# Will this change to a Trainium2 kernel pass its check?

The kernel runs 3 model parts in a row (pythia, gemma, granited) on the 8 cores of one Trainium2 chip. It is written with Tile and Bass and kept as a source tree under src/, which a build step joins into one file. The check builds it, runs it in the instruction-level simulator with the race detector on, and compares the outputs with a reference. The source before the change passes.

## The change

~~~diff
--- a/src/common/exchange.py
+++ b/src/common/exchange.py
@@ -77,10 +77,10 @@
                 self.cc.wait_inc(recv, arrivals(rank), acquire=[out])
         (end,) = ends
         self.exchange.sent.append((self, sent, end, source, key))
-    def to_pair(self, halves, mine):
+    def to_pair(self, halves, mine, key=None):
         self.send(lambda rank: [
             (peer, halves[:, rank % 2], mine) for peer in (rank & ~1, rank | 1)
-        ], DMA_ENGINES // 2, halves, mine, lambda rank: DMA_ENGINES)
+        ], DMA_ENGINES // 2, halves, mine, lambda rank: DMA_ENGINES, key)
     def take_own(self, out, source, parts, parts_of, key=None):
         self.send(lambda rank: [(rank, *part) for part in parts_of(rank)], 1, out, source, lambda rank: parts, key)
     def behind_arrival(self, reader):
--- a/src/gemma/layer.py
+++ b/src/gemma/layer.py
@@ -1,6 +1,7 @@
-from src.common.names import BF16, F32
+from src.common.names import BF16, F32, P
 from src.common.program import Layer
 from src.common.rows import RowLayout
+from src.gemma.config import NCH, TC
 from src.gemma.loads import all_loads
 from src.gemma.plan import SCRATCH, WINDOWS
 from src.gemma.tables import build_mask
@@ -28,5 +29,9 @@
     def build_early(self):
         self.open_window("pair")
         build_mask(self)
+        for name in ("ss_x", "r_x"):
+            self.t[name] = self.shelf("tables").tile(name, [P, NCH], F32)
         self.layout = RowLayout(self.nc, self.shelf("sums"), self.shelf("tables"), self.ident)
+    def place_tail(self):
+        self.tile("kv_mine", [P, NCH, 2, TC], BF16, "kv_mine")
 
--- a/src/gemma/plan.py
+++ b/src/gemma/plan.py
@@ -8,9 +8,9 @@
     "w_q": area(106.5, 9, "p_out", "g_k"),
     "w_o": area(115.5, 9, "p_out", "g_mid"),
     "rotary": area(124.5, 2, "p_out", "g_mid"),
-    "gain_row": area(152.5, 4.5, "p_out", "g_attn"),
+    "gain_row": area(152.5, 4.5, "p_out", "p_outb"),
     "gain_a": area(157, 4.5, "p_out", "g_k"),
-    "kv_all": area(161.5, 4, "p_out", "g_o"),
+    "kv_all": area(161.5, 4, "p_out", "g_mid"),
     "mask": area(165.5, 0.75, "p_out", "g_o"),
     "tables": area(166.25, 3.25, "p_out", "g_last"),
     "x_rows": area(169.5, 2.25, "p_out", "g_last"),
@@ -22,32 +22,32 @@
     "xT": area(57.5, 13.5, "g_attn", "g_k"),
     "qT": area(71, 2, "g_attn", "g_o"),
     "kT": area(73, 2, "g_attn", "g_o"),
-    "kv_mine": area(75, 2, "g_attn", "g_o"),
+    "kv_mine": area(55.5, 2, "p_tail", "g_o"),
     "h2T0": area(127.5, 4.5, "g_attn", "g_last"),
-    "h2T": area(132, 13.5, "g_attn", "r1e"),
+    "h2T": area(132, 13.5, "g_attn", "r1d"),
     "a_work": area(174.5, 14, "g_attn", "g_last"),
-    "q_work": area(193, 4, "g_attn", "g_o"),
-    "junk": area(147.5, 5, "g_attn", "g_j"),
+    "q_work": area(152.5, 4, "p_tail", "g_o"),
+    "junk": area(147.5, 5, "p_tail", "g_k"),
     "xT_first": area(188.5, 4.5, "p_out", "g_attn"),
     "small": area(198.5, 8.25, "g_attn", "r2e"),
     "w_gu1a": area(77.5, 15, "g_j", "r0e"),
     "w_gu1b": area(92.5, 4.5, "g_k", "r0e"),
     "w_gu1c": area(97, 7.5, "g_o", "r0e"),
-    "w_gu2a": area(57.5, 13.5, "g_o", "r1e"),
-    "w_gu2b": area(104.5, 10.5, "g_o", "r1e"),
-    "w_gu2c": area(147.5, 3, "g_o", "r1e"),
+    "w_gu2a": area(57.5, 13.5, "g_o", "r1d"),
+    "w_gu2b": area(104.5, 10.5, "g_o", "r1d"),
+    "w_gu2c": area(147.5, 3, "g_o", "r1d"),
     "act0": area(145.5, 1, "g_mid", "g_last"),
-    "act1": area(145.5, 1.5, "g_rows", "r1e"),
+    "act1": area(145.5, 1.5, "g_rows", "r1d"),
     "hid0": area(54.25, 2.25, "g_mid", "g_d3"),
     "hid1": area(47.5, 6.75, "g_rows", "r2e"),
-    "w_down00": area(150.5, 10.25, "g_o", "g_d0"),
+    "w_down00": area(150.5, 10.25, "g_mid", "g_d0"),
     "w_down01": area(115.5, 10.25, "g_late", "g_d1"),
     "w_down02": area(27, 10.25, "g_late", "g_d2"),
     "w_down03": area(37.25, 10.25, "g_last", "g_d3"),
     "w_down10": area(77.5, 10.25, "r1a", "r2e"),
-    "w_down11": area(57.5, 10.25, "r2a", "r2e"),
-    "w_down12": area(104.5, 10.25, "r2a", "r2e"),
-    "w_down13": area(132, 10.25, "r2a", "r2e"),
+    "w_down11": area(57.5, 10.25, "r1e", "r2e"),
+    "w_down12": area(104.5, 10.25, "r1e", "r2e"),
+    "w_down13": area(132, 10.25, "r1e", "r2e"),
     "recv0": area(188.5, 4.5, "g_last", "r0a"),
     "recv1": area(87.75, 4.5, "r1b", "r2e"),
     "recv2": area(92.25, 4.5, "r1b", "r2e"),
--- a/src/gemma/qkv.py
+++ b/src/gemma/qkv.py
@@ -33,7 +33,7 @@
     L.nc.scalar.activation(L.kv_mine[:, c], L.ps_kv[c][:], ACTF.Copy, scale=L.r_x[:, c : c + 1])
 def step_kvx(L, c):
     halves = L.kv_all[:, c].rearrange("p h m f -> p h (m f)")
-    L.pair.to_pair(halves, L.kv_mine[:, c].rearrange("p m f -> p (m f)"))
+    L.pair.to_pair(halves, L.kv_mine[:, c].rearrange("p m f -> p (m f)"), ("kv", c))
 def rotate(L, c, who, multiply):
     by = []
     for i, tag in enumerate(("by_cos", "by_sin")):
--- a/src/gemma/stage_attention.py
+++ b/src/gemma/stage_attention.py
@@ -16,28 +16,29 @@
     "rb": oproj.step_rb, "x1": oproj.step_x1, "yc": oproj.step_yc, "tz": oproj.step_tz, "rc": oproj.step_rc,
     "rd": oproj.step_rd, "h": oproj.step_h, "th2": oproj.step_th2, "he": oproj.step_he, "hx": oproj.step_hx,
     "w": up.step_w, "u": up.step_u, "g": up.step_g, "gm": up.step_gm,
-    "add_one_to_gains": add_one_to_gains, "take_x_rows": take_x_rows, "rows": lambda L: L.open_window("rows"),
+    "add_one_to_gains": add_one_to_gains, "xr": take_x_rows, "rows": lambda L: L.open_window("rows"),
 }
 STEPS = """
-sq0 rs0 rp0 kve0 kvx0 tx10 sq1 tx11 xe10 xe11 tx12 rs1
-xe12 rp1 k1 q0 v1 rq0 qa1 kve1 rk0 kvx1 take_x_rows rows sq2 tx20 tx21 xe20 tx22 enter_j q1 xe22 xe21 tq0 tk0 qe0 qa2 ke0
-rq1 s0 k2 th0 mm0 ex0 tx30 sq3 v2 pn0 rs2 xe30 rp2 tp0 tx31 q2 xe31 pe0 rs3 rk1 kve2 a0 tx32
-kvx2 me0 tq1 o00 qe1 o01 od00 o02 oc01 o03 od02 tk1 oc03 o04 ke1 o05 xe32 px00 rp3 o06 oc05 s1
-od06 o07 th1 od04 k3 oc07 mm1 px01 enter_k ex1 v3 pn1 rq2 qa3 kve3 kvx3 add_one_to_gains rk2 tq2 tp1 q3 pe1 qe2 tk2 a1
-ke2 rq3 me1 enter_o s2 o10 th2 o11 ap0 oc11 mm2 od10 ex2 tq3 o12 o13 ya0 od12 qe3 pn2 ts0 oc13 yg0 o14
-o15 ra0 tp2 rk3 rb0 oc15 o16 o17 warm5 px10 oc17 x10 pe2 tk3 od14 yc0 a2 od16 me2 tz0 ke3 px11 o20 rc0
-s3 rd0 od20 o21 o22 h0 oc21 o23 th3 o24 th20 mm3 o25 warm4 he0 od24 ex3 hx0 pn3 tp3 o26 pe3 od26 oc23
-o27 oc25 a3 oc27 warm4 ap1 me3 px21 o30 ya1 o31 oc31 ts1 o32 ra1 yg1 o33 rb1 od22 oc33 x11 px20 o34
-o35 od30 yc1 od32 tz1 px30 enter_mid w0 load_third rc1 rd1 h1 g0 oc35 th21 u0 he1 hx1 gm0 o36 od36 ap2 ya2 ts2 o37 ra2
-w1 rb2 oc37 od34 yg2 px31 x12 yc2 tz2 enter_late g1 u1 rc2 rd2 h2 gm1 w2 th22 g2 he2 hx2 u2 gm2 w3 g3 u3 gm3
-w4 g4 ap3 enter_last ya3 u4 gm4 ts3 ra3 yg3 rb3 x13 w5 g5 yc3 tz3 u5 gm5 rc3 rd3 h3 w6 g6 th23 he3 hx3 open_end u6 gm6
-early w7 g7 u7 gm7 w8 g8 u8 gm8
+rows tq0 qe0 rk0 tx10 xe10 tk0 ke0 tx11 s0 xe11 th0 tx12 mm0 xe12 ex0 xr0 xr1 xr2 pn0 tp0 pe0 k1 a0 me0
+o00 od00 o01 oc01 o02 od02 o03 oc03 px00 o04 od04 o05 oc05 o06 od06 o07 oc07 px01
+tx20 v1 xe20 kve1 kvx1 tx21 xe21 tx22 xe22 enter_j qa1 rs2 rp2 q1 sq3 rq1 k2 v2 xr3 kve2 kvx2 tx30 xe30 tx31 xe31
+rs3 rp3 rk1 tq1 qe1 tk1 ke1 ap0 ya0 yg0 s1 th1 tx32 xe32 enter_k mm1 ts0 ra0 rb0 ex1 qa2 x10 pn1 yc0 tp1 pe1 tz0
+rc0 rd0 a1 me1 q2 h0 rq2 th20 he0 hx0 add_one_to_gains
+k3 rk2 tk2 ke2 tq2 qe2 o10 od10 o11 oc11 s2 th2 o12 od12 o13 oc13 px10 mm2 v3 ex2 kve3 kvx3 o14 od14 o15 oc15 pn2
+o16 od16 o17 oc17 px11 tp2 pe2 qa3 a2 me2 q3 rq3 enter_o o20 od20 o21 oc21 tq3 qe3 o22 od22 o23 oc23 px20 rk3
+o24 od24 o25 oc25 tk3 ke3 o26 od26 o27 oc27 px21 s3 th3 mm3 ex3 pn3
+enter_mid w0 load_third g0 tp3 pe3 u0 gm0 a3 me3 ap1 ya1 yg1 w1 g1 ts1 ra1 rb1 x11 u1 gm1 yc1 tz1 rc1 rd1 h1
+o30 od30 o31 oc31 o32 od32 o33 oc33 px30 th21 he1 hx1 o34 od34 o35 oc35 o36 od36 o37 oc37 px31 w2 g2 u2 gm2
+ap2 ya2 yg2 enter_late ts2 ra2 rb2 x12 w3 g3 yc2 tz2 rc2 rd2 h2 u3 gm3 th22 he2 hx2 w4 g4 u4 gm4 ap3 enter_last ya3 yg3
+ts3 ra3 rb3 x13 w5 g5 yc3 tz3 rc3 rd3 h3 u5 gm5 th23 he3 hx3 open_end w6 g6 u6 gm6 early w7 g7 u7 gm7 w8 g8 u8 gm8
 """
 def enter_j(L):
-    L.exchange.settle_key("x_rows")
+    for c in range(3):
+        L.exchange.settle_key(("x_rows", c))
     L.arena.enter("g_j")
     L.loads.until("gate_up10")
 def enter_k(L):
+    L.exchange.settle_key(("x_rows", 3))
     L.arena.enter("g_k")
     L.loads.until("gate_up11")
 def enter_o(L):
@@ -50,6 +51,8 @@
     for key in ("gate_up22", "w_down00"):
         L.loads.until(key)
 def enter_mid(L):
+    for c in range(NCH):
+        L.exchange.settle_key(("kv", c))
     L.arena.enter("g_mid")
     L.hid = {0: L.place("hid0", [P, MJ, 1, TC], BF16)}
 def enter_late(L):
@@ -68,11 +71,11 @@
 def first_steps(L, y0):
     L.x = y0
     step = lambda do: lambda *numbers: do(L, *numbers)
-    return {name: step(TABLE[name]) for name in ("tx", "xe", "k", "v", "qa")}
+    steps = {name: step(TABLE[name]) for name in "tx xe sq rs rp k v kve kvx qa q rq".split()}
+    return {**steps, "exp": lambda: L.nc.scalar.preload_act_table_set("exp_and_others")}
 def run(L, others):
     alloc_rows(L)
     L.qT = L.place("qT", [P, 2, NCH, TC], BF16)
     L.kT = L.place("kT", [P, 2, NCH, TC], BF16)
-    L.kv_mine = L.place("kv_mine", [P, NCH, 2, TC], BF16)
     run_script(STEPS, {**TABLE, **others, "open_end": open_first}, L, nc=L.nc)
 
--- a/src/gemma/tables.py
+++ b/src/gemma/tables.py
@@ -14,15 +14,12 @@
     L.gain_a = L.place("gain_a", [P, KD, TC], BF16)
     L.nc.vector.tensor_scalar(L.gain_a[:], raw[:].unsqueeze(2).to_broadcast([P, KD, TC]), 1.0, None, ALU.add)
 def alloc_rows(L):
-    L.ss_x = L.small("ss_x", [P, NCH], F32)
-    L.r_x = L.small("r_x", [P, NCH], F32)
     L.gains = L.small("gains", [P, 3, DS], F32)
     L.x1 = L.small("x1", [P, NCH, DS], F32)
 def add_one_to_gains(L):
     L.nc.gpsimd.tensor_scalar(L.gains[:], L.gains_raw[:], 1.0, None, ALU.add)
-def take_x_rows(L):
-    for c in range(NCH):
-        L.x.own_rows(L.pair, L.x_rows[:, c, :], c, DS, "x_rows")
+def take_x_rows(L, c):
+    L.x.own_rows(L.pair, L.x_rows[:, c, :], c, DS, ("x_rows", c))
 def rotary(L, i, c):
     return L.rotary[0][:, i, 0, :] if c == 0 else L.rotary[1][:, i, c - 1, :]
 
--- a/src/granited/stage_decoder.py
+++ b/src/granited/stage_decoder.py
@@ -14,13 +14,13 @@
 )
 ORDERS = (
     "kv q score r0b open0 L2 soft V20 turn mix r0c L1 tanh V21 M2 U30 U31 G3 V30 input out "
-    "r0d L9 V31 M3 U40 U41 G4 V40 V41 M4 gate_up silu r0e L5 U50 U51 G5 V50 V51 M5 down send ahead "
-    "next0 next1 next2 next3 U60",
-    "r1a L5 kv q score r1b W1 L3 O soft V60 turn mix r1c L2 tanh U61 G6 V61 M6 U70 U71 G7 out r1d L2 V70 V71 M7 U80 U81 G8 "
-    "gate_up silu r1e L4 V80 V81 M8 D10 D11 X10 down send ahead next0 next1 next2 next3 D20 D21 X20 D30 D31 X30",
-    "r2a open1 W1 L1 kv q score r2b W1 L1 soft D12 turn mix tanh D13 X11 D22 D23 X21 D32 D33 X31 r2c W1 L5 out "
-    "D14 D15 X12 D24 D25 X22 D34 D35 X32 D16 D17 X13 D26 D27 X23 r2d gate_up silu D36 D37 X33 S1 N1 F1 S2 N2 F2 "
-    "r2e down last S3 N3 F3 stores_behind Y1 Y2 Y3",
+    "r0d L9 V31 M3 U40 U41 G4 V40 V41 M4 gate_up silu r0e L5 U50 U51 G5 V50 V51 M5 U60 U61 G6 down send ahead "
+    "next0 next1 next2 next3 V60 V61 M6",
+    "r1a L5 kv q score r1b W1 L3 O soft U70 turn mix r1c L2 tanh U71 G7 V70 V71 M7 out r1d L2 U80 U81 G8 V80 V81 M8 "
+    "gate_up silu r1e L4 W1 D10 D11 X10 D20 D21 X20 D30 D31 X30 down send ahead next0 next1 next2 next3",
+    "r2a open1 W1 L1 kv q score r2b W1 L1 soft D12 turn mix tanh D13 X11 D22 D23 X21 D32 D33 X31 r2c L5 out "
+    "D14 D15 X12 D24 D25 X22 D34 D35 X32 r2d gate_up silu D16 D17 X13 D26 D27 X23 D36 D37 X33 S1 N1 F1 "
+    "r2e down last S2 N2 F2 S3 N3 F3 stores_behind Y1 Y2 Y3",
 )
 def begin(L, y):
     L.nc.scalar.preload_act_table_set(LN_EXP)
--- a/src/pythia/plan.py
+++ b/src/pythia/plan.py
@@ -18,16 +18,16 @@
     "mixt": area(185, 3, "p_attn", "p_outb"),
     "mix": area(188, 1.25, "p_attn", "p_up"),
     "tables": area(189.25, 3.75, "p_norm", "p_up"),
-    "small": area(193, 13.75, "p_norm", "p_outb"),
+    "small": area(193, 13.75, "p_norm", "p_tail"),
     "w_down0": area(0, 25, "p_up", "p_out"),
     "w_o0": area(25, 7.5, "p_up", "p_out"),
     "w_down1": area(32.5, 25, "p_up", "p_outb"),
     "w_o1": area(127.5, 7.5, "p_up", "p_outb"),
     "hid": area(142.5, 10, "p_up", "p_outb"),
-    "xbs": area(135, 5, "p_out", "p_outb"),
-    "xs": area(140, 2.5, "p_out", "p_outb"),
-    "got": area(57.5, 20, "p_out", "p_outb"),
-    "part": area(174.5, 7.5, "p_out", "p_outb"),
+    "xbs": area(135, 5, "p_out", "p_tail"),
+    "xs": area(140, 2.5, "p_out", "p_tail"),
+    "got": area(57.5, 20, "p_out", "p_tail"),
+    "part": area(174.5, 7.5, "p_out", "p_tail"),
     "warming": banks(7, 1, "p_norm"),
     "vectors": banks(0, 1, "p_norm"),
     "angles": banks(4, 1, "p_norm"),
@@ -38,7 +38,7 @@
     "scores": banks(0, 8, "p_attn", "p_up"),
     "mixed": banks(0, 3, "p_attn", "p_up"),
     "up": banks(0, 2, "p_up"),
-    "summed": banks(0, 8, "p_out", "p_outb"),
+    "summed": banks(0, 8, "p_out", "p_tail"),
 }
 SCORES, MIXED = (0, 1, 4, 4), (0, 0, 2, 2)
 SPLIT = D // 2
--- a/src/pythia/stage_out.py
+++ b/src/pythia/stage_out.py
@@ -7,7 +7,7 @@
 from src.pythia.plan import REGIONS, SPLIT
 SCRIPT = (
     "m0 s0 m1 s1 r0 g0 gain m2 s2 r1 g1 early m3 half s3 r2 g2 m4 load s4 r3 g3 m5 load s5 r4 g4 m6 s6 r5 g5 m7 s7 m8 s8 m9 s9 r6 g6 "
-    "tx00 tx01 xe00 xe01 tx02 xe02 k0 v0 qa0 r7 g7 r8 r9 g9"
+    "tail tx00 tx01 xe00 xe01 sq0 tx02 xe02 rs0 rp0 k0 v0 kve0 kvx0 sq1 exp qa0 q0 sq2 r7 g7 rq0 rs1 rp1 r8 r9 g9"
 )
 def load_residual(L):
     nc, ins = L.nc, L.ins
--- a/src/schedule.py
+++ b/src/schedule.py
@@ -10,7 +10,7 @@
 from src.pythia import stage_norm as pythia_norm
 from src.pythia import stage_out as pythia_out
 from src.pythia.plan import WINDOWS
-STAGES = "p_norm p_attn p_up p_out p_outb g_attn g_j g_k g_o g_mid g_late g_last g_d0 g_d1 g_d2 g_d3 g_rows".split()
+STAGES = "p_norm p_attn p_up p_out p_outb p_tail g_attn g_j g_k g_o g_mid g_late g_last g_d0 g_d1 g_d2 g_d3 g_rows".split()
 STAGES += [f"r{l}{part}" for l in range(3) for part in "abcde"]
 STAGES.insert(STAGES.index("r0b"), "r0s")
 SHARED = {
@@ -22,6 +22,9 @@
 def half(program, gemma):
     program.arena.enter("p_outb")
     gemma.loads.until("gate_up00")
+def tail(program, gemma):
+    program.arena.enter("p_tail")
+    gemma.place_tail()
 def run(program):
     enter = program.arena.enter
     pythia, gemma, granited = Layer(program, "pythia", WINDOWS), Gemma(program), Granited(program)
@@ -37,6 +40,7 @@
     pythia_out.run(pythia, {
         **gemma_attention.first_steps(gemma, pythia.y), "gain": lambda: spread_gain_a(gemma),
         "early": gemma.build_early, "half": lambda: half(program, gemma), "load": lambda: gemma.loads.some(1),
+        "tail": lambda: tail(program, gemma),
     })
     enter("g_attn")
     gemma_attention.run(gemma, {"early": lambda L: granited.load_early()})
~~~

## Review

The change adds a key to to_pair in src/common/exchange.py. Which semaphores does a send use, who waits on them, and what do sent entries and settle_key do?

~~~text
$ cat -n src/common/exchange.py | sed -n '1,80p'
1	from typing import NamedTuple
2	import concourse.bass as bass
3	from concourse.libnrt import PhysicalAddress, get_dma_mask_from_physical, logical_to_physical_core_id
4	from src.common.names import CORES, ENG, GROUP
5	from src.common.order import no_dep
6	GATHER = "R p f -> S p R f"
7	SCATTER = "R p S f -> S p R f"
8	RING = 64
9	IN_FLIGHT = 6
10	DMA_ENGINES = 16
11	class Spec(NamedTuple):
12	    buffers: dict
13	    arrivals: int
14	    counted: bool = False
15	    @property
16	    def slots(self):
17	        return self.arrivals + (IN_FLIGHT if self.counted else 0)
18	class Exchange:
19	    def __init__(self, tc):
20	        self.tc, self.nc = tc, tc.nc
21	        self.sent = []
22	        self.seen = []
23	        self.windows = 0
24	    def open(self, name, buffers, slots, counted=False):
25	        self.windows += 1
26	        return Window(self, name, buffers, slots, counted)
27	    def settle(self, left=0):
28	        while len(self.sent) > left:
29	            self.wait_sent(0)
30	    def settle_key(self, key):
31	        for i in reversed(range(len(self.sent))):
32	            if self.sent[i][4] == key:
33	                self.wait_sent(i)
34	    def wait_sent(self, i):
35	        window, slot, n, source, _ = self.sent.pop(i)
36	        window.cc.wait_inc(slot, n, acquire_for_writing=[source], block_collective=True)
37	        window.free_sent.append(slot)
38	class Window:
39	    def __init__(self, exchange, name, buffers, slots, counted):
40	        self.exchange, self.counted = exchange, counted
41	        every = [b[:] for b in buffers]
42	        sems = RING if exchange.windows == 1 else slots
43	        with exchange.tc.collective(replica_groups=GROUP, sems=sems, shared_outs=every, stream=name) as cc:
44	            cc.wait_entry_barrier(synchronizes=every)
45	        self.cc, self.free, self.free_sent = cc, list(cc.sems)[-slots:], []
46	    def slot(self):
47	        return self.free.pop(0)
48	    def sent_slot(self):
49	        if not self.counted:
50	            return None
51	        self.exchange.settle(IN_FLIGHT - 1)
52	        return self.free_sent.pop() if self.free_sent else self.slot()
53	    def gather(self, out, in_, pattern, key=None, **sizes):
54	        self._broadcast("repeat", out, in_, pattern, key, sizes)
55	    def scatter(self, out, in_, pattern, key=None, **sizes):
56	        self._broadcast("rearrange", out, in_, pattern, key, sizes)
57	    def _broadcast(self, form, out, in_, pattern, key, sizes):
58	        sent, recv = self.sent_slot(), self.slot()
59	        inc = self.cc.remote_dma_broadcast_einops(
60	            out, in_, remote_sem=recv, local_sem=sent, sizes=sizes or None, **{form: pattern}
61	        )
62	        self.exchange.seen.append(self.cc.wait_inc(recv, inc, acquire=[out]).ins)
63	        if self.counted:
64	            n = self.exchange.nc.gpsimd.remote_dma_broadcast_local_sem_inc
65	            self.exchange.sent.append((self, sent, n, in_, key))
66	        else:
67	            self.exchange.seen.append(self.cc.last_trigger.ins)
68	    def send(self, moves_of, engines, out, source, arrivals, key=None):
69	        sent, recv = self.sent_slot(), self.slot()
70	        ends = set()
71	        for arm in self.exchange.tc.SwitchCoreId([ENG.Pool], n=128):
72	            rank = arm.logical % CORES
73	            moves = moves_of(rank)
74	            self.cc.remote_dma_fused(transfers_to(arm, moves, recv.sem, engines), local_sem=sent)
75	            ends.add(len(moves) * engines)
76	            if arrivals(rank):
77	                self.cc.wait_inc(recv, arrivals(rank), acquire=[out])
78	        (end,) = ends
79	        self.exchange.sent.append((self, sent, end, source, key))
80	    def to_pair(self, halves, mine):
~~~

exchange.py lines 34 to 37: wait_sent waits for the local semaphore. In src/gemma/stage_attention.py, what is the old order of steps, and which enters and settles stand between them?

~~~text
$ cat -n src/gemma/stage_attention.py | sed -n '1,77p'
1	from src.common.names import BF16, P
2	from src.common.order import run_script
3	from src.gemma import attention, oproj, qkv
4	from src.gemma import stage_up as up
5	from src.gemma.config import MJ, NCH, TC
6	from src.gemma.stage_down import open_first
7	from src.gemma.tables import add_one_to_gains, alloc_rows, take_x_rows
8	TABLE = {
9	    "sq": qkv.step_sq, "rs": qkv.step_rs, "rp": qkv.step_rp, "tx": qkv.step_tx, "xe": qkv.step_xe, "k": qkv.step_k,
10	    "v": qkv.step_v, "kve": qkv.step_kve, "kvx": qkv.step_kvx, "rk": qkv.step_rk, "qa": qkv.step_qa,
11	    "q": qkv.step_q, "rq": qkv.step_rq, "tk": qkv.step_tk, "tq": qkv.step_tq, "ke": qkv.step_ke, "qe": qkv.step_qe,
12	    "s": attention.step_s, "th": attention.step_th, "mm": attention.step_mm, "ex": attention.step_ex,
13	    "pn": attention.step_pn, "tp": attention.step_tp, "pe": attention.step_pe, "a": attention.step_a,
14	    "me": attention.step_me, "o": oproj.step_o, "od": oproj.step_od, "oc": oproj.step_oc, "px": oproj.step_px,
15	    "ap": oproj.step_ap, "ya": oproj.step_ya, "yg": oproj.step_yg, "ts": oproj.step_ts, "ra": oproj.step_ra,
16	    "rb": oproj.step_rb, "x1": oproj.step_x1, "yc": oproj.step_yc, "tz": oproj.step_tz, "rc": oproj.step_rc,
17	    "rd": oproj.step_rd, "h": oproj.step_h, "th2": oproj.step_th2, "he": oproj.step_he, "hx": oproj.step_hx,
18	    "w": up.step_w, "u": up.step_u, "g": up.step_g, "gm": up.step_gm,
19	    "add_one_to_gains": add_one_to_gains, "take_x_rows": take_x_rows, "rows": lambda L: L.open_window("rows"),
20	}
21	STEPS = """
22	sq0 rs0 rp0 kve0 kvx0 tx10 sq1 tx11 xe10 xe11 tx12 rs1
23	xe12 rp1 k1 q0 v1 rq0 qa1 kve1 rk0 kvx1 take_x_rows rows sq2 tx20 tx21 xe20 tx22 enter_j q1 xe22 xe21 tq0 tk0 qe0 qa2 ke0
24	rq1 s0 k2 th0 mm0 ex0 tx30 sq3 v2 pn0 rs2 xe30 rp2 tp0 tx31 q2 xe31 pe0 rs3 rk1 kve2 a0 tx32
25	kvx2 me0 tq1 o00 qe1 o01 od00 o02 oc01 o03 od02 tk1 oc03 o04 ke1 o05 xe32 px00 rp3 o06 oc05 s1
26	od06 o07 th1 od04 k3 oc07 mm1 px01 enter_k ex1 v3 pn1 rq2 qa3 kve3 kvx3 add_one_to_gains rk2 tq2 tp1 q3 pe1 qe2 tk2 a1
27	ke2 rq3 me1 enter_o s2 o10 th2 o11 ap0 oc11 mm2 od10 ex2 tq3 o12 o13 ya0 od12 qe3 pn2 ts0 oc13 yg0 o14
28	o15 ra0 tp2 rk3 rb0 oc15 o16 o17 warm5 px10 oc17 x10 pe2 tk3 od14 yc0 a2 od16 me2 tz0 ke3 px11 o20 rc0
29	s3 rd0 od20 o21 o22 h0 oc21 o23 th3 o24 th20 mm3 o25 warm4 he0 od24 ex3 hx0 pn3 tp3 o26 pe3 od26 oc23
30	o27 oc25 a3 oc27 warm4 ap1 me3 px21 o30 ya1 o31 oc31 ts1 o32 ra1 yg1 o33 rb1 od22 oc33 x11 px20 o34
31	o35 od30 yc1 od32 tz1 px30 enter_mid w0 load_third rc1 rd1 h1 g0 oc35 th21 u0 he1 hx1 gm0 o36 od36 ap2 ya2 ts2 o37 ra2
32	w1 rb2 oc37 od34 yg2 px31 x12 yc2 tz2 enter_late g1 u1 rc2 rd2 h2 gm1 w2 th22 g2 he2 hx2 u2 gm2 w3 g3 u3 gm3
33	w4 g4 ap3 enter_last ya3 u4 gm4 ts3 ra3 yg3 rb3 x13 w5 g5 yc3 tz3 u5 gm5 rc3 rd3 h3 w6 g6 th23 he3 hx3 open_end u6 gm6
34	early w7 g7 u7 gm7 w8 g8 u8 gm8
35	"""
36	def enter_j(L):
37	    L.exchange.settle_key("x_rows")
38	    L.arena.enter("g_j")
39	    L.loads.until("gate_up10")
40	def enter_k(L):
41	    L.arena.enter("g_k")
42	    L.loads.until("gate_up11")
43	def enter_o(L):
44	    L.arena.enter("g_o")
45	    for key in ("gate_up12", "gate_up20"):
46	        L.loads.until(key)
47	def load_third(L):
48	    section = L.loads.until("gate_up21")
49	    L.stream.hold_section(section, L.h2_arrived, "leave the DMA engines to the exchanges of the first chunk")
50	    for key in ("gate_up22", "w_down00"):
51	        L.loads.until(key)
52	def enter_mid(L):
53	    L.arena.enter("g_mid")
54	    L.hid = {0: L.place("hid0", [P, MJ, 1, TC], BF16)}
55	def enter_late(L):
56	    L.arena.enter("g_late")
57	    for key in ("w_down01", "w_down02"):
58	        L.loads.until(key)
59	def enter_last(L):
60	    for c in (2, 3):
61	        L.exchange.settle_key(("part_o", c))
62	    L.arena.enter("g_last")
63	    L.loads.until("w_down03")
64	TABLE.update({
65	    "warm": lambda L, n: L.consts.warm_up(L.acc([P, 512]), n), "enter_j": enter_j, "enter_k": enter_k, "enter_o": enter_o, "enter_mid": enter_mid, "load_third": load_third, "enter_late": enter_late,
66	    "enter_last": enter_last,
67	})
68	def first_steps(L, y0):
69	    L.x = y0
70	    step = lambda do: lambda *numbers: do(L, *numbers)
71	    return {name: step(TABLE[name]) for name in ("tx", "xe", "k", "v", "qa")}
72	def run(L, others):
73	    alloc_rows(L)
74	    L.qT = L.place("qT", [P, 2, NCH, TC], BF16)
75	    L.kT = L.place("kT", [P, 2, NCH, TC], BF16)
76	    L.kv_mine = L.place("kv_mine", [P, NCH, 2, TC], BF16)
77	    run_script(STEPS, {**TABLE, **others, "open_end": open_first}, L, nc=L.nc)
~~~

The change moves kv_mine, ss_x and r_x and starts sq, rs, rp, kve, kvx and q steps within Pythia's last stage. In src/gemma/qkv.py, which tiles and engines does each of these steps use?

~~~text
$ cat -n src/gemma/qkv.py | sed -n '1,65p'
1	from src.common.attention import rotate as turn
2	from src.common.names import ACTF, ALU, BF16, F32, P
3	from src.common.norms import inverse_root_pool, mean_plus_eps, square_sum
4	from src.common.pe import accumulate, transposes
5	from src.gemma.config import D, EPS, KD, TC
6	from src.gemma.tables import rotary
7	def step_sq(L, c):
8	    junk = L.scratch("junk", [P, D], BF16)
9	    square_sum(L.nc, junk[:], L.x.tiles[c][:, 0:D], L.ss_x[:, c : c + 1])
10	def step_rs(L, c):
11	    mean_plus_eps(L.nc, L.r_x[:, c : c + 1], L.ss_x[:, c : c + 1], D, EPS)
12	def step_rp(L, c):
13	    r = L.r_x[:, c : c + 1]
14	    inverse_root_pool(L.nc, r, r, L.consts.columns[-0.5][:])
15	def step_tx(L, c, g):
16	    tp = L.ps_x[c, g] = L.turned([P, 6, TC])
17	    x = L.x.tiles[c][:, 0:D].rearrange("t (p k) -> t k p", k=KD)
18	    transposes(L.nc, [(tp[:, i, :], x[:, 6 * g + i, :]) for i in range(6)], L.ident[:])
19	def step_xe(L, c, g):
20	    if c not in L.xT:
21	        L.xT[c] = L.place("xT", [P, KD, TC], BF16, bufs=3) if c else L.place("xT_first", [P, KD, TC], BF16)
22	    ks = slice(6 * g, 6 * g + 6)
23	    L.nc.vector.tensor_tensor(L.xT[c][:, ks, :], L.ps_x[c, g][:], L.gain_a[:, ks, :], ALU.mult)
24	def project(L, ps, c, w, first=0, end=KD):
25	    pairs = [(L.xT[c][:, k, :], w[k]) for k in range(first, end)]
26	    accumulate(L.nc, ps, pairs, start=(first == 0), stop=(end == KD))
27	def step_k(L, c):
28	    L.ps_kv[c] = L.acc([P, 2, P])
29	    project(L, L.ps_kv[c][:, 0, :], c, L.w_k)
30	def step_v(L, c):
31	    project(L, L.ps_kv[c][:, 1, :], c, L.w_v)
32	def step_kve(L, c):
33	    L.nc.scalar.activation(L.kv_mine[:, c], L.ps_kv[c][:], ACTF.Copy, scale=L.r_x[:, c : c + 1])
34	def step_kvx(L, c):
35	    halves = L.kv_all[:, c].rearrange("p h m f -> p h (m f)")
36	    L.pair.to_pair(halves, L.kv_mine[:, c].rearrange("p m f -> p (m f)"))
37	def rotate(L, c, who, multiply):
38	    by = []
39	    for i, tag in enumerate(("by_cos", "by_sin")):
40	        by.append(L.scratch(tag, [P, 2, P], F32))
41	        multiply(by[i][:], rotary(L, i, c).unsqueeze(1).to_broadcast([P, 2, P]))
42	    rot = L.rotated[who, c] = L.scratch("rotated", [P, 2, P], BF16)
43	    turn(L.nc, *([t[:, half] for half in range(2)] for t in (rot, *by)))
44	def step_rk(L, c):
45	    rotate(L, c, "k", lambda out, table: L.nc.vector.tensor_tensor(
46	        out, L.kv_all[:, c, :, 0, :], table, ALU.mult))
47	def step_qa(L, c):
48	    L.ps_q[c] = L.acc([P, 2, P])
49	    project(L, L.ps_q[c][:], c, L.w_q, end=KD // 2)
50	def step_q(L, c):
51	    project(L, L.ps_q[c][:], c, L.w_q, first=KD // 2)
52	def step_rq(L, c):
53	    rotate(L, c, "q", lambda out, table: L.nc.vector.scalar_tensor_tensor(
54	        out, L.ps_q[c][:], L.r_x[:, c : c + 1], table, ALU.mult, ALU.mult))
55	def transpose_rotated(L, c, who):
56	    tp = L.ps_rot[who, c] = L.turned([P, 2, TC])
57	    transposes(L.nc, [(tp[:, half, :], L.rotated[who, c][:, half, :]) for half in range(2)], L.ident[:])
58	def step_tk(L, c):
59	    transpose_rotated(L, c, "k")
60	def step_tq(L, c):
61	    transpose_rotated(L, c, "q")
62	def step_ke(L, c):
63	    L.nc.vector.tensor_copy(L.kT[:, :, c, :], L.ps_rot["k", c][:])
64	def step_qe(L, c):
65	    L.nc.scalar.copy(L.qT[:, :, c, :], L.ps_rot["q", c][:])
~~~

The change moves Gemma steps into Pythia's last script. In src/pythia/stage_out.py, what do the m steps do?

~~~text
$ cat -n src/pythia/stage_out.py | sed -n '1,49p'
1	import concourse.bass as bass
2	from src.common.columns import Columns
3	from src.common.handover import Output
4	from src.common.names import ALU, BF16, CORES, F32, P
5	from src.common.pe import accumulate
6	from src.pythia.config import D, HW, MIX_TILES, NT
7	from src.pythia.plan import REGIONS, SPLIT
8	SCRIPT = (
9	    "m0 s0 m1 s1 r0 g0 gain m2 s2 r1 g1 early m3 half s3 r2 g2 m4 load s4 r3 g3 m5 load s5 r4 g4 m6 s6 r5 g5 m7 s7 m8 s8 m9 s9 r6 g6 "
10	    "tx00 tx01 xe00 xe01 tx02 xe02 k0 v0 qa0 r7 g7 r8 r9 g9"
11	)
12	def load_residual(L):
13	    nc, ins = L.nc, L.ins
14	    pid = L.program.rank_on("sync")
15	    x = ins["x"][:, :].rearrange("(t p) f -> p t f", p=P)
16	    xs = L.tile("xs", [P, NT, HW], BF16, "xs")
17	    bs = L.small("bs", [P, 2, HW], BF16)
18	    xbs = L.tile("xbs", [P, NT, HW], F32, "xbs")
19	    bias = L.small("bias_s", [P, HW], F32)
20	    for tiles in (slice(0, NT - 1), slice(NT - 1, NT)):
21	        for _, f0, split in [region for region in REGIONS if region[0] == tiles.start]:
22	            c, at = sum(split), f0 // CORES
23	            cols = bass.ds(pid * c + f0, c)
24	            L.stream.load(nc.sync, xs[:, tiles, at : at + c], x[:, tiles, cols])
25	            for n, name in enumerate(("b_o", "b_down")):
26	                L.stream.load(nc.sync, bs[:, n, at : at + c], ins[name][cols].partition_broadcast(P))
27	        nc.gpsimd.tensor_tensor(out=bias[:], in0=bs[:, 0, :], in1=bs[:, 1, :], op=ALU.add)
28	        for t in range(NT)[tiles]:
29	            nc.gpsimd.tensor_tensor(out=xbs[:, t, :], in0=xs[:, t, :], in1=bias[:], op=ALU.add)
30	def begin(L):
31	    L.y = Output.place(L, [f"y0{i}" for i in range(NT)], [P, D])
32	    L.open_window("out_window", *L.y.tiles)
33	    L.columns = Columns(L, L.out_window, REGIONS, L.got, L.xbs, L.y, late=3, by_all=2)
34	    L.next_bank = 2
35	def run(L, others):
36	    L.columns.run(SCRIPT, lambda chunk: chunk_matmuls(L, chunk), others)
37	def chunk_matmuls(L, chunk):
38	    r = chunk.region
39	    tok, half = slice(r.i * P, (r.i + 1) * P), r.f0 // SPLIT
40	    part, w_o, w_down = chunk.place_part(), L.w_o[half], L.w_down[half]
41	    w = max(w for w in range(1, 513) if chunk.width % w == 0)
42	    for f in range(0, chunk.width, w):
43	        ps = L.bank("summed", (P, w), n=L.next_bank % 8)
44	        L.next_bank += 1
45	        of = lambda rows: chunk.of_weight(rows, half * SPLIT, f, w)
46	        pairs = [(L.mixt[0 : r1 - r0, j, tok], of(w_o[0 : r1 - r0, j, :])) for j, (r0, r1) in enumerate(MIX_TILES)]
47	        pairs += [(hid[:, m_, tok], of(w_down[m])) for m, (hid, m_) in enumerate(L.hid)]
48	        accumulate(L.nc, ps[:], pairs)
49	        L.nc.scalar.copy(part[:, f : f + w], ps[:])
~~~

Pythia's stage_out.py lines 37 to 49 show that m steps read mixt, w_o, hid and w_down, and the copies go to scalar. In src/common/columns.py, what do the r and g steps read and write?

~~~text
$ cat -n src/common/columns.py | sed -n '1,71p'
1	from src.common.exchange import GATHER, SCATTER
2	from src.common.names import ALU, BF16, CORES, F32, P
3	from src.common.order import run_script
4	from src.common.sums import add_on_dve, add_on_pe
5	class Columns:
6	    def __init__(self, layer, window, plan, got, residual, output, late, by_all):
7	        self.L, self.window, self.got, self.residual, self.output = layer, window, got, residual, output
8	        widths = [c for _, _, split in plan for c in split]
9	        self.pitch = 2 * CORES * max(widths)
10	        self.rooms = [max(widths[n::2]) for n in range(2)]
11	        self.chunks = []
12	        for n, (i, f0, split) in enumerate(plan):
13	            region = Region(self, i, f0, sum(split) * CORES, n >= len(plan) - by_all)
14	            for k, c in enumerate(split):
15	                count = len(self.chunks)
16	                self.chunks.append(Chunk(region, count, sum(split[:k]), c, count >= len(widths) - late))
17	    @staticmethod
18	    def arrivals(plan):
19	        return sum(1 + len(split) for _, _, split in plan)
20	    def run(self, script, matmuls, others):
21	        run_script(script, {
22	            "m": lambda k: matmuls(self.chunks[k]),
23	            "s": lambda k: self.chunks[k].scatter(),
24	            "r": lambda k: self.chunks[k].reduce(),
25	            "g": lambda k: self.chunks[k].region.gather(),
26	            **others,
27	        })
28	class Region:
29	    def __init__(self, columns, i, f0, width, by_all):
30	        self.columns, self.i, self.f0, self.width, self.by_all = columns, i, f0, width, by_all
31	        self.c, self.slot = width // CORES, f0 // CORES
32	        self.got, self.every = columns.got[:, i, f0 : f0 + width], columns.output.tiles[i][:, f0 : f0 + width]
33	        self.mine = None
34	    def gather(self):
35	        columns, c = self.columns, self.c
36	        columns.window.gather(self.every.rearrange("p (r c) -> p r c", c=c), self.mine[:, 0:c], GATHER)
37	        where = slice(self.i * P, (self.i + 1) * P), slice(self.f0, self.f0 + self.width)
38	        columns.window.behind_arrival(columns.output.store(where, self.every, self.by_all))
39	class Chunk:
40	    def __init__(self, region, n, at, c, late):
41	        self.region, self.n, self.at, self.c, self.late = region, n, at, c, late
42	        self.width = c * CORES
43	        self.got = region.got[:, at * CORES : at * CORES + self.width].rearrange("p (r c) -> p r c", c=c)
44	    def of_weight(self, w, first, f, width):
45	        r = self.region
46	        f0 = r.f0 - first
47	        if self.c == r.c:
48	            return w[:, f0 + f : f0 + f + width]
49	        ranks = slice(f // self.c, (f + width) // self.c)
50	        return w[:, f0 : f0 + r.width].rearrange("p (r c) -> p r c", c=r.c)[:, ranks, self.at : self.at + self.c]
51	    def place_part(self):
52	        columns = self.region.columns
53	        self.part = columns.L.place("part", [P, self.width], BF16, self.n % 3 * columns.pitch)
54	        return self.part
55	    def scatter(self):
56	        src = self.part[:].rearrange("p (s c) -> p s c", c=self.c)
57	        self.region.columns.window.scatter(self.got, src, SCATTER)
58	    def reduce(self):
59	        r, columns, c = self.region, self.region.columns, self.c
60	        L, nc = columns.L, columns.L.nc
61	        if self.late:
62	            total = L.bank("summed", (P, c), n=6 + self.n % 2)[:]
63	            add_on_pe(nc, total, [L.ident[:]] * CORES, self.got)
64	        else:
65	            scratch = L.small(f"scratch{self.n % 2}", [P, 4, columns.rooms[self.n % 2]], F32)[:, :, 0:c]
66	            total, first = add_on_dve(nc, scratch, self.got)
67	            columns.window.behind_arrival(first)
68	        if r.mine is None:
69	            r.mine = L.small(f"mine{self.n % 3}", [P, columns.residual.shape[-1]], BF16)
70	        residual = columns.residual[:, r.i, r.slot + self.at : r.slot + self.at + c]
71	        nc.vector.tensor_tensor(out=r.mine[:, self.at : self.at + c], in0=total, in1=residual, op=ALU.add)
~~~

The scripts contain new names such as xr0, exp and tail. In src/common/order.py, how does run_script split a step into a name and numbers, and does it reorder or add dependencies?

~~~text
$ cat -n src/common/order.py | sed -n '1,25p'
1	from contextlib import nullcontext
2	from concourse import mybir
3	def run_script(script, table, *args, bulk=iter(()), nc=None):
4	    for word in script.split():
5	        if word.isdigit():
6	            for _ in range(int(word)):
7	                next(bulk, None)
8	            continue
9	        cut = next(n for n in (len(word) - 1, len(word) - 2, len(word)) if word[:n] in table)
10	        name, digits = word[:cut], word[cut:]
11	        numbers = [int(digits)] if digits.startswith("-") else map(int, digits)
12	        with nc.named_scope(word) if nc else nullcontext():
13	            table[name](*args, *numbers)
14	    for _ in bulk:
15	        pass
16	def no_dep(tc, later, earlier, why):
17	    tc.declare_no_dep(later, earlier, reason=why)
18	def behind(tc, later, earlier, why):
19	    tc.add_manual_dep(
20	        later, earlier.name, mybir.DependencyInfo(mybir.DependencyClass.Sync, mybir.DependencyReason.DATA), reason=why
21	    )
22	def see_all(tc, engine, done):
23	    nop = engine.nop()
24	    for ins in done:
25	        behind(tc, nop.ins, ins, "wait here, not at the exit")
~~~

The new script interleaves the o, od, oc, px and norm steps differently. In src/gemma/oproj.py, which ring tiles, sends and engines do those steps use?

~~~text
$ cat -n src/gemma/oproj.py | sed -n '1,80p'
1	from src.common.exchange import GATHER
2	from src.common.names import ALU, BF16, CORES, F32, P
3	from src.common.norms import inverse_root_pool, mean_plus_eps, square_sum
4	from src.common.pe import accumulate, product, transposes
5	from src.common.rows import ROWS
6	from src.gemma.config import D, DS, EPS
7	def step_o(L, c, b):
8	    ps = L.ps_y[c, b] = L.acc([P, DS])
9	    accumulate(L.nc, ps[:], [
10	        (L.mix_mine[c][:, half, :], L.w_o[half][:, b * DS : (b + 1) * DS]) for half in range(2)
11	    ])
12	def o_part(L, c):
13	    if c not in L.part_o:
14	        L.exchange.settle_key(("part_o", c - 2))
15	        L.part_o[c] = L.place("part_o", [P, CORES, DS], BF16, bufs=2)
16	    return L.part_o[c]
17	def step_od(L, c, b):
18	    L.nc.vector.tensor_copy(o_part(L, c)[:, b, :], L.ps_y[c, b][:])
19	def step_oc(L, c, b):
20	    L.nc.scalar.copy(o_part(L, c)[:, b, :], L.ps_y[c, b][:])
21	def step_px(L, c, half):
22	    blocks = slice(4 * half, 4 * half + 4)
23	    L.layout.scatter(L.rows, L.t[f"recv_o{c}"][:, blocks, :], L.part_o[c][:, blocks, :], ("part_o", c))
24	def row_sum(L, sums):
25	    total = L.turned([P, 1], F32)
26	    L.layout.row_sums(total, sums)
27	    return total
28	def row_mean(L, r, total):
29	    mean_plus_eps(L.nc, r[:], total[:], D, EPS)
30	def power(L, r):
31	    inverse_root_pool(L.nc, r[:], r[:], L.consts.columns[-0.5][:])
32	def step_ap(L, c):
33	    L.ps_sum[c] = L.short([P, DS])
34	    L.layout.add_parts(L.ps_sum[c], L.t[f"recv_o{c}"])
35	def step_ya(L, c):
36	    L.st_mine[0, c] = L.scratch("st", [P, 1], F32)
37	    junk = L.scratch("junk_y", [P, DS], BF16)
38	    square_sum(L.nc, junk[:], L.ps_sum[c][:], L.st_mine[0, c][:])
39	def step_yg(L, c):
40	    L.yg[c] = L.scratch("yg", [P, DS], F32)
41	    L.nc.vector.tensor_tensor(L.yg[c][:], L.ps_sum[c][:], L.gains[:, 0, :], ALU.mult)
42	def step_ts(L, c):
43	    L.total[0, c] = row_sum(L, L.st_mine[0, c])
44	def step_ra(L, c):
45	    L.r1[c] = L.scratch("r1", [P, 1], F32)
46	    row_mean(L, L.r1[c], L.total[0, c])
47	def step_rb(L, c):
48	    power(L, L.r1[c])
49	def step_x1(L, c):
50	    L.nc.vector.scalar_tensor_tensor(
51	        L.x1[:, c, :], L.yg[c][:], L.r1[c][:], L.x_rows[:, c, :], ALU.mult, ALU.add
52	    )
53	def step_yc(L, c):
54	    L.st_mine[1, c] = L.scratch("su", [P, 1], F32)
55	    junk = L.scratch("junk_y", [P, DS], BF16)
56	    square_sum(L.nc, junk[:], L.x1[:, c, :], L.st_mine[1, c][:])
57	def step_tz(L, c):
58	    L.total[1, c] = row_sum(L, L.st_mine[1, c])
59	def step_rc(L, c):
60	    L.r2[c] = L.scratch("r2", [P, 1], F32)
61	    row_mean(L, L.r2[c], L.total[1, c])
62	def step_rd(L, c):
63	    power(L, L.r2[c])
64	def step_h(L, c):
65	    L.h2[c] = L.scratch("h2", [P, DS], BF16)
66	    L.nc.vector.scalar_tensor_tensor(
67	        L.h2[c][:], L.x1[:, c, :], L.r2[c][:], L.gains[:, 1, :], ALU.mult, ALU.mult
68	    )
69	    L.h2_left[c] = L.scratch("h2_left", [P, 2, CORES, ROWS], BF16)
70	    left = L.h2[c][:, 2 * P :].rearrange("p (m o f) -> p m o f", m=2, o=1)
71	    own = L.layout.own_block[:].rearrange("p (m b f) -> p m b f", m=1, f=1)
72	    shape = [P, 2, CORES, ROWS]
73	    L.nc.vector.tensor_tensor(
74	        L.h2_left[c][:], left.to_broadcast(shape), own.to_broadcast(shape), ALU.mult
75	    )
76	def step_th2(L, c):
77	    tp = L.ps_h[c] = L.turned([P, 2, P])
78	    transposes(L.nc, [(tp[:, j, :], L.h2[c][:, j * P : (j + 1) * P]) for j in range(2)], L.ident[:])
79	    left = L.ps_left[c] = L.short([P, 2, ROWS])
80	    for m in range(2):
~~~

columns.py lines 34 to 38 show that g writes y0 by gather, and sq1 and sq2 will stand before g7. Hazard one: sq2 reads an ungathered region. In src/pythia/plan.py, which tile does each chunk serve?

~~~text
$ cat -n src/pythia/plan.py | sed -n '1,47p'
1	from src.common.arena import area, banks
2	from src.common.columns import Columns
3	from src.common.exchange import Spec
4	from src.common.names import P
5	from src.pythia.config import D, NT
6	AREAS = {
7	    "w_qkv": area(0, 37.5, "p_norm", "p_attn"),
8	    "ha": area(37.5, 20, "p_norm", "p_attn"),
9	    "w_up": area(57.5, 50, "p_norm", "p_up"),
10	    "hm": area(107.5, 20, "p_norm", "p_up"),
11	    "x": area(127.5, 20, "p_norm"),
12	    "xn": area(147.5, 10, "p_norm"),
13	    "qkv": area(157.5, 7.5, "p_norm", "p_up"),
14	    "rows": area(165, 7.5, "p_norm"),
15	    "prob": area(165, 8, "p_attn", "p_up"),
16	    "pt": area(173, 4, "p_attn", "p_up"),
17	    "qkt": area(177, 8, "p_norm", "p_up"),
18	    "mixt": area(185, 3, "p_attn", "p_outb"),
19	    "mix": area(188, 1.25, "p_attn", "p_up"),
20	    "tables": area(189.25, 3.75, "p_norm", "p_up"),
21	    "small": area(193, 13.75, "p_norm", "p_outb"),
22	    "w_down0": area(0, 25, "p_up", "p_out"),
23	    "w_o0": area(25, 7.5, "p_up", "p_out"),
24	    "w_down1": area(32.5, 25, "p_up", "p_outb"),
25	    "w_o1": area(127.5, 7.5, "p_up", "p_outb"),
26	    "hid": area(142.5, 10, "p_up", "p_outb"),
27	    "xbs": area(135, 5, "p_out", "p_outb"),
28	    "xs": area(140, 2.5, "p_out", "p_outb"),
29	    "got": area(57.5, 20, "p_out", "p_outb"),
30	    "part": area(174.5, 7.5, "p_out", "p_outb"),
31	    "warming": banks(7, 1, "p_norm"),
32	    "vectors": banks(0, 1, "p_norm"),
33	    "angles": banks(4, 1, "p_norm"),
34	    "biases": banks(6, 2, "p_norm"),
35	    "x_turned": banks(4, 3, "p_norm"),
36	    "proj": banks(0, 8, "p_norm", "p_attn"),
37	    "turned": banks(3, 1, "p_norm", "p_up"),
38	    "scores": banks(0, 8, "p_attn", "p_up"),
39	    "mixed": banks(0, 3, "p_attn", "p_up"),
40	    "up": banks(0, 2, "p_up"),
41	    "summed": banks(0, 8, "p_out", "p_outb"),
42	}
43	SCORES, MIXED = (0, 1, 4, 4), (0, 0, 2, 2)
44	SPLIT = D // 2
45	REGIONS = [(i, 0, (160,)) for i in range(NT)] + [(i, SPLIT, (160,)) for i in range(NT - 1)]
46	REGIONS += [(NT - 1, SPLIT, (96,)), (NT - 1, SPLIT + 768, (48, 16))]
47	WINDOWS = {"out_window": Spec({"got": ("got", [P, NT, D])}, Columns.arrivals(REGIONS))}
~~~

plan.py lines 45 and 46 close hazard one: tiles 0 to 2 end with chunks 4 to 6, before sq2. New hazard: the new script has yg0 and h0 ahead of add_one_to_gains, and oproj.py lines 41 and 67 read L.gains. Who writes or places gains in src/?

~~~text
$ grep -rnE 'gains|add_one' src
src/gemma/layer.py:27:        self.loads.until("gains")
src/gemma/tables.py:19:    L.gains = L.small("gains", [P, 3, DS], F32)
src/gemma/tables.py:21:def add_one_to_gains(L):
src/gemma/tables.py:22:    L.nc.gpsimd.tensor_scalar(L.gains[:], L.gains_raw[:], 1.0, None, ALU.add)
src/gemma/stage_attention.py:7:from src.gemma.tables import add_one_to_gains, alloc_rows, take_x_rows
src/gemma/stage_attention.py:19:    "add_one_to_gains": add_one_to_gains, "take_x_rows": take_x_rows, "rows": lambda L: L.open_window("rows"),
src/gemma/stage_attention.py:26:od06 o07 th1 od04 k3 oc07 mm1 px01 enter_k ex1 v3 pn1 rq2 qa3 kve3 kvx3 add_one_to_gains rk2 tq2 tp1 q3 pe1 qe2 tk2 a1
src/gemma/loads.py:9:def gains(L):
src/gemma/loads.py:10:    L.gains_raw = L.shelf("tables").tile("gains_raw", [P, 3, DS], BF16)
src/gemma/loads.py:12:    return Load("gains", L.gains_raw, [
src/gemma/loads.py:13:        (L.gains_raw[:, i, :], L.ins[name][:].rearrange("(b o f) -> b o f", b=CORES, o=1).to_broadcast(rows))
src/gemma/loads.py:66:    yield gains(L)
src/gemma/stage_down.py:31:    nc.vector.tensor_tensor(L.y2[c][:], L.ps_y2[c][:], L.gains[:, 2, :], ALU.mult)
src/gemma/oproj.py:41:    L.nc.vector.tensor_tensor(L.yg[c][:], L.ps_sum[c][:], L.gains[:, 0, :], ALU.mult)
src/gemma/oproj.py:67:        L.h2[c][:], L.x1[:, c, :], L.r2[c][:], L.gains[:, 1, :], ALU.mult, ALU.mult
src/granited/tables.py:37:        self.gains = take("gains", [128, 2, LAYERS, 16], BF16)
src/granited/tables.py:39:            L.stream.load(nc.scalar, self.gains[:, which], L.ins[name].rearrange("l (q j) -> q l j", q=128))
src/granited/residual.py:32:    gain = L.tables.gains[:, which, l, :].unsqueeze(2).to_broadcast([128, 16, B])
~~~

What does src/gemma/tables.py place in small, and where is gains first written?

~~~text
$ cat -n src/gemma/tables.py | sed -n '1,27p'
1	from src.common.consts import triangle
2	from src.common.names import ALU, BF16, F32, P
3	from src.common.pe import turn_rows
4	from src.gemma.config import DS, KD, MASKED, NCH, TC
5	def build_mask(L):
6	    L.mask = L.place("mask", [P, 3, TC], BF16)
7	    L.nc.gpsimd.memset(L.mask[:], 0.0)
8	    triangle(L.nc, L.mask[:, 0, :], MASKED, ahead=True)
9	    triangle(L.nc, L.mask[:, 2, :], MASKED)
10	def spread_gain_a(L):
11	    ps, raw = L.short([P, KD, 1]), L.shelf("tables").tile("ga_raw", [P, KD], BF16)
12	    turn_rows(L.nc, ps, L.gain_row[0:1], L.ident, KD)
13	    L.nc.vector.tensor_copy(raw[:], ps[:, :, 0])
14	    L.gain_a = L.place("gain_a", [P, KD, TC], BF16)
15	    L.nc.vector.tensor_scalar(L.gain_a[:], raw[:].unsqueeze(2).to_broadcast([P, KD, TC]), 1.0, None, ALU.add)
16	def alloc_rows(L):
17	    L.ss_x = L.small("ss_x", [P, NCH], F32)
18	    L.r_x = L.small("r_x", [P, NCH], F32)
19	    L.gains = L.small("gains", [P, 3, DS], F32)
20	    L.x1 = L.small("x1", [P, NCH, DS], F32)
21	def add_one_to_gains(L):
22	    L.nc.gpsimd.tensor_scalar(L.gains[:], L.gains_raw[:], 1.0, None, ALU.add)
23	def take_x_rows(L):
24	    for c in range(NCH):
25	        L.x.own_rows(L.pair, L.x_rows[:, c, :], c, DS, "x_rows")
26	def rotary(L, i, c):
27	    return L.rotary[0][:, i, 0, :] if c == 0 else L.rotary[1][:, i, c - 1, :]
~~~

tables.py line 22 is the one write of Gemma's gains. Does Tile's Python code or a stub raise on a read of a tile without a producer?

~~~text
$ grep -rnE '(check_uninit|uninit|read_before_write|without a (write|producer)|no producer|read of .{0,30}(released|unwritten|unallocated)|raise .*(released|unwritten))' lib/concourse
(library or docs, not printed)
~~~

The hits include the argument check_uninitialized_reads at timeline_sim.py line 176 and bass_interp_rust.pyi line 453; none of them names a Tile refusal. The grep pointed to lib/concourse/bass_interp_rust.pyi, lines 453, 465, 1131 and 1165. Does the simulator's stub describe how reads of uninitialised SBUF are tracked?

~~~text
$ cat -n lib/concourse/bass_interp_rust.pyi | sed -n '1120,1180p'
(library or docs, not printed)
~~~

The stub names sb_shadow and check_uninitialized_reads=True, and _assert_arena_tile_intact, which likely track the last writer of SBUF bytes; no read line shows a build refusal of an early read. Open: the PSUM slot choice for k1 held across o00 to o07. Does the changed kernel fail at yg0?

## Verdict

1. The change starts Gemma steps at p_tail, moves areas, keys the kv sends, and reorders the scripts.
2. Weightiest hazard: Gemma's gains. alloc_rows (tables.py line 19) only places it; line 22, in add_one_to_gains, is its one writer in the grep over src/. Readers are step_yg (oproj.py line 41), step_h (line 67) and stage_down.py line 31. Old STEPS had add_one_to_gains on line 26, ahead of yg0 on line 27 and h0 on line 29. New STEPS has "ap0 ya0 yg0" and "q2 h0" before "hx0 add_one_to_gains". run_script calls in that order, so the vector engine's yg0 reads gains with no prior write. The bytes at 198.5 KB belonged to Pythia's small (193 to 206.75 KB). The simulator likely reports this read.
3. sq2 before g7: closed by plan.py lines 45 to 46; tiles 0 to 2 end with chunks 4 to 6.
4. kv_mine (55.5 to 57.5) against hid0 (54.25 to 56.5): closed by the new settle of ("kv", c) in enter_mid before hid0 is placed.
5. Open: k1's accumulator is held across o00 to o07; the slot choice was not read. Old qa2 was held likewise, so weighed lower.

Forecast: bad read.

## The check

~~~text
tile_stack_pythia_gemma_granited.py: 50 modules, 2503 lines
E   concourse.bass_interp.WorkerFailure: Worker process crashed during simulation: 3 (exit code 1), 5 (exit code -15), 6 (exit code 1), 8 (exit code 1)
E   Worker 3 raised RuntimeError: Attempt to read data for sbuf tensor gemma_small_0_2521 (id: 202) accessed memory that's potentially conflicting with
E     - pythia_small_4672_1346 (debug: Some(OpDebugInfo(OpDebugInfoData { op_name: None, tensorizer_id: None, filename: Some("tile_stack_pythia_gemma_granited.py"), lineno: Some(85), bass_funcname: Some("common_arena__Arena.tile"), kernel_name: Some("test_tile_stack_pythia_gemma_granited:timed_kernel"), 
E     - pythia_small_5952_2116 (debug: Some(OpDebugInfo(OpDebugInfoData { op_name: None, tensorizer_id: None, filename: Some("tile_stack_pythia_gemma_granited.py"), lineno: Some(85), bass_funcname: Some("common_arena__Arena.tile"), kernel_name: Some("test_tile_stack_pythia_gemma_granited:timed_kernel"), 
E    [len(self.mem_ids) = 534]
E   caused by RuntimeError: in instruction I-4447: OpDebugInfo(OpDebugInfoData { op_name: None, tensorizer_id: None, filename: Some("tile_stack_pythia_gemma_granited.py"), lineno: Some(1254), bass_funcname: Some("gemma_oproj__step_yg"), kernel_name: Some("test_tile_stack_pythia_gemma_granited:timed_kernel/yg0"), 
E   (The other workers' errors are in this exception's `raised`, and on stderr.)
1 failed
~~~

## Finding the cause

The check fails at yg0: gemma_small_0, which holds gains, still carried bytes of pythia_small_4672 and pythia_small_5952, so the early read is confirmed. In src/gemma/stage_attention.py, how do the changed STEPS lines stand exactly, for moving add_one_to_gains ahead of yg0?

~~~text
$ cat -n src/gemma/stage_attention.py | sed -n '18,62p'
18	    "w": up.step_w, "u": up.step_u, "g": up.step_g, "gm": up.step_gm,
19	    "add_one_to_gains": add_one_to_gains, "xr": take_x_rows, "rows": lambda L: L.open_window("rows"),
20	}
21	STEPS = """
22	rows tq0 qe0 rk0 tx10 xe10 tk0 ke0 tx11 s0 xe11 th0 tx12 mm0 xe12 ex0 xr0 xr1 xr2 pn0 tp0 pe0 k1 a0 me0
23	o00 od00 o01 oc01 o02 od02 o03 oc03 px00 o04 od04 o05 oc05 o06 od06 o07 oc07 px01
24	tx20 v1 xe20 kve1 kvx1 tx21 xe21 tx22 xe22 enter_j qa1 rs2 rp2 q1 sq3 rq1 k2 v2 xr3 kve2 kvx2 tx30 xe30 tx31 xe31
25	rs3 rp3 rk1 tq1 qe1 tk1 ke1 ap0 ya0 yg0 s1 th1 tx32 xe32 enter_k mm1 ts0 ra0 rb0 ex1 qa2 x10 pn1 yc0 tp1 pe1 tz0
26	rc0 rd0 a1 me1 q2 h0 rq2 th20 he0 hx0 add_one_to_gains
27	k3 rk2 tk2 ke2 tq2 qe2 o10 od10 o11 oc11 s2 th2 o12 od12 o13 oc13 px10 mm2 v3 ex2 kve3 kvx3 o14 od14 o15 oc15 pn2
28	o16 od16 o17 oc17 px11 tp2 pe2 qa3 a2 me2 q3 rq3 enter_o o20 od20 o21 oc21 tq3 qe3 o22 od22 o23 oc23 px20 rk3
29	o24 od24 o25 oc25 tk3 ke3 o26 od26 o27 oc27 px21 s3 th3 mm3 ex3 pn3
30	enter_mid w0 load_third g0 tp3 pe3 u0 gm0 a3 me3 ap1 ya1 yg1 w1 g1 ts1 ra1 rb1 x11 u1 gm1 yc1 tz1 rc1 rd1 h1
31	o30 od30 o31 oc31 o32 od32 o33 oc33 px30 th21 he1 hx1 o34 od34 o35 oc35 o36 od36 o37 oc37 px31 w2 g2 u2 gm2
32	ap2 ya2 yg2 enter_late ts2 ra2 rb2 x12 w3 g3 yc2 tz2 rc2 rd2 h2 u3 gm3 th22 he2 hx2 w4 g4 u4 gm4 ap3 enter_last ya3 yg3
33	ts3 ra3 rb3 x13 w5 g5 yc3 tz3 rc3 rd3 h3 u5 gm5 th23 he3 hx3 open_end w6 g6 u6 gm6 early w7 g7 u7 gm7 w8 g8 u8 gm8
34	"""
35	def enter_j(L):
36	    for c in range(3):
37	        L.exchange.settle_key(("x_rows", c))
38	    L.arena.enter("g_j")
39	    L.loads.until("gate_up10")
40	def enter_k(L):
41	    L.exchange.settle_key(("x_rows", 3))
42	    L.arena.enter("g_k")
43	    L.loads.until("gate_up11")
44	def enter_o(L):
45	    L.arena.enter("g_o")
46	    for key in ("gate_up12", "gate_up20"):
47	        L.loads.until(key)
48	def load_third(L):
49	    section = L.loads.until("gate_up21")
50	    L.stream.hold_section(section, L.h2_arrived, "leave the DMA engines to the exchanges of the first chunk")
51	    for key in ("gate_up22", "w_down00"):
52	        L.loads.until(key)
53	def enter_mid(L):
54	    for c in range(NCH):
55	        L.exchange.settle_key(("kv", c))
56	    L.arena.enter("g_mid")
57	    L.hid = {0: L.place("hid0", [P, MJ, 1, TC], BF16)}
58	def enter_late(L):
59	    L.arena.enter("g_late")
60	    for key in ("w_down01", "w_down02"):
61	        L.loads.until(key)
62	def enter_last(L):
~~~

gains takes over bytes of Pythia's small, some of them source of gathers sent with local_sem None (exchange.py lines 49 to 62). Where does lib/concourse/tile.py say when a source of such a broadcast may be overwritten?

~~~text
$ grep -rnE '(local_sem|acquire_for_writing|last_trigger)' lib/concourse/tile.py
(library or docs, not printed)
~~~

The crash list names workers 3, 5, 6 and 8, and the printed message is that of worker 3. Do the other errors in check.log name the same instruction and tile, or a second fault?

~~~text
$ grep -rnE '(raised|RuntimeError|caused by|Race|in instruction)' check.log
18:RuntimeError: in instruction I-4447: OpDebugInfo(OpDebugInfoData { op_name: None, tensorizer_id: None, filename: Some("tile_stack_pythia_gemma_granited.py"), lineno: Some(1254), bass_funcname: Some("gemma_oproj__step_yg"), kernel_name: Some("test_tile_stack_pythia_gemma_granited:ti
34:RuntimeError: Attempt to read data for sbuf tensor gemma_small_0_2521 (id: 202) accessed memory that's potentially conflicting with
39:RuntimeError: in instruction I-4447: OpDebugInfo(OpDebugInfoData { op_name: None, tensorizer_id: None, filename: Some("tile_stack_pythia_gemma_granited.py"), lineno: Some(1254), bass_funcname: Some("gemma_oproj__step_yg"), kernel_name: Some("test_tile_stack_pythia_gemma_granited:ti
55:RuntimeError: Attempt to read data for sbuf tensor gemma_small_0_2521 (id: 202) accessed memory that's potentially conflicting with
60:RuntimeError: in instruction I-4447: OpDebugInfo(OpDebugInfoData { op_name: None, tensorizer_id: None, filename: Some("tile_stack_pythia_gemma_granited.py"), lineno: Some(1254), bass_funcname: Some("gemma_oproj__step_yg"), kernel_name: Some("test_tile_stack_pythia_gemma_granited:ti
76:RuntimeError: Attempt to read data for sbuf tensor gemma_small_0_2521 (id: 202) accessed memory that's potentially conflicting with
81:RuntimeError: in instruction I-4447: OpDebugInfo(OpDebugInfoData { op_name: None, tensorizer_id: None, filename: Some("tile_stack_pythia_gemma_granited.py"), lineno: Some(1254), bass_funcname: Some("gemma_oproj__step_yg"), kernel_name: Some("test_tile_stack_pythia_gemma_granited:ti
97:RuntimeError: Attempt to read data for sbuf tensor gemma_small_0_2521 (id: 202) accessed memory that's potentially conflicting with
115:E   Worker 3 raised RuntimeError: Attempt to read data for sbuf tensor gemma_small_0_2521 (id: 202) accessed memory that's potentially conflicting with
119:E   caused by RuntimeError: in instruction I-4447: OpDebugInfo(OpDebugInfoData { op_name: None, tensorizer_id: None, filename: Some("tile_stack_pythia_gemma_granited.py"), lineno: Some(1254), bass_funcname: Some("gemma_oproj__step_yg"), kernel_name: Some("test_tile_stack_pythia_ge
120:E   (The other workers' errors are in this exception's `raised`, and on stderr.)
~~~

tile.py line 1122, which is about remote_dma to one core, points to a semaphore that frees the source when no local_sem is named; a write over the source of Pythia's gathers, which are broadcasts, likely waits in the same way. check.log names yg0's read of gemma_small_0 in each listed error. Does moving add_one_to_gains ahead of yg0 let the check pass?

The message names gemma_small_0, read by step_yg in yg0, whose bytes were last written through pythia_small_4672 and pythia_small_5952. That tile is Gemma's gains: alloc_rows places it first in small once ss_x and r_x have moved to the tables shelf. Its one writer is add_one_to_gains (src/gemma/tables.py). run_script issues steps in script order. In the new STEPS of src/gemma/stage_attention.py, yg0 stands on line 25 and h0 on line 26, but add_one_to_gains ends line 26, so oproj.py lines 41 and 67 read gains ahead of its write. The old script had the write first. The rewritten STEPS lines set it off. The patch moves the step to the end of line 24, before both readers.

~~~diff
--- a/src/gemma/stage_attention.py
+++ b/src/gemma/stage_attention.py
@@ -21,9 +21,9 @@
 STEPS = """
 rows tq0 qe0 rk0 tx10 xe10 tk0 ke0 tx11 s0 xe11 th0 tx12 mm0 xe12 ex0 xr0 xr1 xr2 pn0 tp0 pe0 k1 a0 me0
 o00 od00 o01 oc01 o02 od02 o03 oc03 px00 o04 od04 o05 oc05 o06 od06 o07 oc07 px01
-tx20 v1 xe20 kve1 kvx1 tx21 xe21 tx22 xe22 enter_j qa1 rs2 rp2 q1 sq3 rq1 k2 v2 xr3 kve2 kvx2 tx30 xe30 tx31 xe31
+tx20 v1 xe20 kve1 kvx1 tx21 xe21 tx22 xe22 enter_j qa1 rs2 rp2 q1 sq3 rq1 k2 v2 xr3 kve2 kvx2 tx30 xe30 tx31 xe31 add_one_to_gains
 rs3 rp3 rk1 tq1 qe1 tk1 ke1 ap0 ya0 yg0 s1 th1 tx32 xe32 enter_k mm1 ts0 ra0 rb0 ex1 qa2 x10 pn1 yc0 tp1 pe1 tz0
-rc0 rd0 a1 me1 q2 h0 rq2 th20 he0 hx0 add_one_to_gains
+rc0 rd0 a1 me1 q2 h0 rq2 th20 he0 hx0
 k3 rk2 tk2 ke2 tq2 qe2 o10 od10 o11 oc11 s2 th2 o12 od12 o13 oc13 px10 mm2 v3 ex2 kve3 kvx3 o14 od14 o15 oc15 pn2
 o16 od16 o17 oc17 px11 tp2 pe2 qa3 a2 me2 q3 rq3 enter_o o20 od20 o21 oc21 tq3 qe3 o22 od22 o23 oc23 px20 rk3
 o24 od24 o25 oc25 tk3 ke3 o26 od26 o27 oc27 px21 s3 th3 mm3 ex3 pn3
~~~

The check likely passes: gains is written before yg0 and h0 in program order, so Tile likely orders both reads behind it. A remaining risk is a later fault that the early stop at yg0 hid, such as in the rearranged Granited orders.

~~~text
tile_stack_pythia_gemma_granited.py: 50 modules, 2503 lines
Relative error of output 0 in the simulator: 3.907e-03
Relative error of output 1 in the simulator: 6.517e-03
Relative error of output 2 in the simulator: 7.707e-03
1 passed
~~~

The fix was run again with one part left out at a time (lines of the changed kernel):
- src/gemma/stage_attention.py:24: needed; without it: E   AssertionError: Releasing unallocated Tile BassTileRelease(name='I-9992', opcode='TileRelease', engine=EngineType.SP, debug=OpDebugInfo(op_name=None, tensorizer_id=None, filename='
- src/gemma/stage_attention.py:26: not needed, the check passes without it.

What is left of the fix, which passes:

~~~diff
--- a/src/gemma/stage_attention.py
+++ b/src/gemma/stage_attention.py
@@ -21,7 +21,7 @@
 STEPS = """
 rows tq0 qe0 rk0 tx10 xe10 tk0 ke0 tx11 s0 xe11 th0 tx12 mm0 xe12 ex0 xr0 xr1 xr2 pn0 tp0 pe0 k1 a0 me0
 o00 od00 o01 oc01 o02 od02 o03 oc03 px00 o04 od04 o05 oc05 o06 od06 o07 oc07 px01
-tx20 v1 xe20 kve1 kvx1 tx21 xe21 tx22 xe22 enter_j qa1 rs2 rp2 q1 sq3 rq1 k2 v2 xr3 kve2 kvx2 tx30 xe30 tx31 xe31
+tx20 v1 xe20 kve1 kvx1 tx21 xe21 tx22 xe22 enter_j qa1 rs2 rp2 q1 sq3 rq1 k2 v2 xr3 kve2 kvx2 tx30 xe30 tx31 xe31 add_one_to_gains
 rs3 rp3 rk1 tq1 qe1 tk1 ke1 ap0 ya0 yg0 s1 th1 tx32 xe32 enter_k mm1 ts0 ra0 rb0 ex1 qa2 x10 pn1 yc0 tp1 pe1 tz0
 rc0 rd0 a1 me1 q2 h0 rq2 th20 he0 hx0 add_one_to_gains
 k3 rk2 tk2 ke2 tq2 qe2 o10 od10 o11 oc11 s2 th2 o12 od12 o13 oc13 px10 mm2 v3 ex2 kve3 kvx3 o14 od14 o15 oc15 pn2
~~~

## Why

In src/gemma/stage_attention.py the changed STEPS call yg0 (line 25) and h0 (line 26) before their only add_one_to_gains, at the end of line 26. That step is the one writer of Gemma's gains (src/gemma/tables.py), which step_yg and step_h in src/gemma/oproj.py read. The run stopped in step_yg at yg0: gemma_small_0, where alloc_rows puts gains, held bytes last written through pythia_small_4672 and pythia_small_5952. With add_one_to_gains at the end of line 24 the check passed, whether the call on line 26 was kept or not. No run isolates h0, because the failing run stopped at yg0.

In these runs the script whose only add_one_to_gains came after yg0 and h0 failed, while the source before the change and both passing versions had one ahead of both.

Read before the verdict: src/common/exchange.py:1-80, src/gemma/stage_attention.py:1-77, src/gemma/qkv.py:1-65, src/pythia/stage_out.py:1-49, src/common/columns.py:1-71, src/common/order.py:1-25, src/gemma/oproj.py:1-80, src/pythia/plan.py:1-47, src/gemma/tables.py:1-27, lib/concourse/bass_interp_rust.pyi:1120-1180.
